# Will this change to a Trainium2 kernel pass its check?

The kernel runs 3 model parts in a row (stable3, qwenmoe, mobilellm) on the 8 cores of one Trainium2 chip. It is written with Tile and Bass and kept as a source tree under src/, which a build step joins into one file. The check builds it, runs it in the instruction-level simulator with the race detector on, and compares the outputs with a reference. The source before the change passes.

## The change

~~~diff
--- a/src/schedule.py
+++ b/src/schedule.py
@@ -17,7 +17,7 @@
 def loads(ins):
     b = qwenmoe_config.loads_down(ins, "b", qwenmoe_config.B)
     return (stable3_config.loads(ins) + qwenmoe_config.loads_in(ins) + qwenmoe_config.loads_down(ins, "a", qwenmoe_config.A)
-            + stable3_rest.loads(ins) + mobilellm_config.loads_project(ins) + mobilellm_config.loads_past(ins, "k") + b[:1]
+            + stable3_rest.loads(ins) + b[:1] + mobilellm_config.loads_project(ins) + mobilellm_config.loads_past(ins, "k")
             + mobilellm_config.loads_past(ins, "v") + b[1:3] + mobilellm_config.loads_out(ins) + b[3:] + mobilellm_config.loads_mlp(ins))
 def run(tc, ins, outs):
     kit = Kit(tc, ins, outs)
@@ -36,16 +36,16 @@
     vectors.spread(kit)
     head.run(kit)
     x.at("h2").slots_to_all(mem["ht2"], mem["h2t"])
-    qwenmoe.run(kit, "qw_down_b0")
+    qwenmoe.run(kit, "mo_k")
     x.at("y1 parts").features_to_owners(mem["gotf"], mem["part2"], MINE, hold=True)
     stable3_rest.run(kit)
+    qwenmoe.rest(kit, (0,))
     x.at("row parts").rows_to_owners((mem["got2"], mem["part2"], 0, 1152), (mem["got_o"], mem["part_o"], 0, 512))
 def third_layer(kit, mem, x):
     nc, outs = kit.nc, kit.outs
     project.run(kit, "mo_up")
     x.at("qkv parts").sequences_to_owners(mem["gq"], mem["pq"])
     keys.run(kit)
-    qwenmoe.rest(kit, (0,))
     attend.run(kit)
     x.at("mix").slots_to_all(mem["mt_all"], mem["mt"])
     qwenmoe.rest(kit, (1, 2))
--- a/src/stable3/rest.py
+++ b/src/stable3/rest.py
@@ -2,7 +2,6 @@
 from src.common.lines import section
 from src.common.products import along
 from src.common.stream import Load
-from src.common.warm import warm
 from src.stable3.config import HID, MAIN
 BANK = 3
 def loads(ins):
@@ -19,6 +18,5 @@
             mms = along(kit, [ps], mem["hid1"][:HID[i], i, :], [w[:HID[i], i, :]], False, i == 6)
         stream.free(mms[-1], "st_rest")
         shown = deal(kit, [(freed, stream.count_of("st_rest"), mem["part_o"][:], ps)])
-        warm(kit, 0, 7)
-        ends(sec, shown, mem["x_all"], mem["hid1"], mem["tab16"], mem["gain2"], mem["part_o"], mem.bank[0], mem.bank[BANK])
+        ends(sec, shown, mem["x_all"], mem["hid1"], mem["tab16"], mem["part_o"], mem.bank[BANK])
 
~~~

## Review

The diff moves the load b[:1] ahead of the mobilellm_config project loads, moves qwenmoe.rest(kit, (0,)) behind stable3_rest.run, and drops warm with gain2 and bank[0] from the ends call. What does src/schedule.py run around these hunks, and in which order?

~~~text
$ cat -n src/schedule.py | sed -n '1,75p'
1	from concourse.engine_type import EngineType
2	from src.common import consts, outputs, vectors
3	from src.common.arena import Arena
4	from src.common.exchange import Exchange, mine_pieces, row_pieces
5	from src.common.kit import Kit
6	from src.common.lines import Line
7	from src.common.stream import Stream
8	from src.mobilellm import attend, finish, keys, mlp, out, project
9	from src.mobilellm import config as mobilellm_config
10	from src.mobilellm.config import MINE
11	from src.qwenmoe import config as qwenmoe_config
12	from src.qwenmoe import head
13	from src.qwenmoe import layer as qwenmoe
14	from src.stable3 import config as stable3_config
15	from src.stable3 import layer as stable3
16	from src.stable3 import rest as stable3_rest
17	def loads(ins):
18	    b = qwenmoe_config.loads_down(ins, "b", qwenmoe_config.B)
19	    return (stable3_config.loads(ins) + qwenmoe_config.loads_in(ins) + qwenmoe_config.loads_down(ins, "a", qwenmoe_config.A)
20	            + stable3_rest.loads(ins) + mobilellm_config.loads_project(ins) + mobilellm_config.loads_past(ins, "k") + b[:1]
21	            + mobilellm_config.loads_past(ins, "v") + b[1:3] + mobilellm_config.loads_out(ins) + b[3:] + mobilellm_config.loads_mlp(ins))
22	def run(tc, ins, outs):
23	    kit = Kit(tc, ins, outs)
24	    mem = kit.mem = Arena(kit.nc)
25	    kit.lines = {name: Line(tc, name) for name in ("xin", "tab", "vin", "small", "place", "pe", "act", "dve", "pool")}
26	    with mem.stack, tc.manual_schedule(engines={EngineType.Pool, EngineType.SP}), Exchange(kit) as x:
27	        kit.stream = Stream(kit, loads(ins))
28	        consts.embed(kit)
29	        first_layer(kit, mem, x)
30	        second_layer(kit, mem, x)
31	        third_layer(kit, mem, x)
32	def first_layer(kit, mem, x):
33	    stable3.run(kit, "qw_up31")
34	    x.at("y0 parts").rows_to_owners((mem["got1"], mem["part1"], 0, 2048))
35	def second_layer(kit, mem, x):
36	    vectors.spread(kit)
37	    head.run(kit)
38	    x.at("h2").slots_to_all(mem["ht2"], mem["h2t"])
39	    qwenmoe.run(kit, "qw_down_b0")
40	    x.at("y1 parts").features_to_owners(mem["gotf"], mem["part2"], MINE, hold=True)
41	    stable3_rest.run(kit)
42	    x.at("row parts").rows_to_owners((mem["got2"], mem["part2"], 0, 1152), (mem["got_o"], mem["part_o"], 0, 512))
43	def third_layer(kit, mem, x):
44	    nc, outs = kit.nc, kit.outs
45	    project.run(kit, "mo_up")
46	    x.at("qkv parts").sequences_to_owners(mem["gq"], mem["pq"])
47	    keys.run(kit)
48	    qwenmoe.rest(kit, (0,))
49	    attend.run(kit)
50	    x.at("mix").slots_to_all(mem["mt_all"], mem["mt"])
51	    qwenmoe.rest(kit, (1, 2))
52	    outputs.rows(kit, "y1a", "got2", 0, 3, 384, 1)
53	    outputs.rows(kit, "y0r", "got_o", 0, 1, 512, 7)
54	    out.run(kit, "mo_down")
55	    x.at("h4").mine_to_all(mem["h4a"], mem["h4b"], mem["pay"], mem["ss_row"], mem["ss_all"])
56	    qwenmoe.rest(kit, (3,))
57	    mlp.run(kit)
58	    x.at("rest parts").rows_to_owners((mem["got2"], mem["part2"], 1152, 2048))
59	    x.at("rows").to_rank0(row_pieces(mem["out0"], mem["y0"], 4, 512) + row_pieces(mem["out0"], mem["y0r"], 1, 512, 2048)
60	                          + row_pieces(mem["out1"], mem["y1a"], 3, 384))
61	    x.at("mlp parts").features_to_owners(mem["got4"], mem["part4"], MINE)
62	    nc.sync.dma_start(out=outs[0][:, :], in_=mem["out0"][:])
63	    nc.sync.dma_start(out=outs[1][:, 0:1152], in_=mem["out1"][:])
64	    outputs.rows(kit, "y1b", "got2", 1152, 2, 448, 6)
65	    x.at("rest rows").to_rank0(row_pieces(mem["out1b"], mem["y1b"], 2, 448))
66	    finish.run(kit)
67	    x.at("y2 rows").to_rank0(mine_pieces(mem["out2"], mem["y2"], MINE))
68	    nc.sync.dma_start(out=outs[1][:, 1152:], in_=mem["out1b"][:])
69	    nc.sync.dma_start(out=outs[2][:, :], in_=mem["out2"][:])
~~~

The order is printed: run, "y1 parts" with hold=True, stable3_rest.run, "row parts" from part2 columns 0 to 1152, while rest (0,) came after keys.run. The moved call is qwenmoe.rest in src/qwenmoe/layer.py, imported at line 13. What do run and rest issue there, and what does the string argument of run do?

~~~text
$ cat -n src/qwenmoe/layer.py | sed -n '1,60p'
1	from src.common.evacuate import ends
2	from src.common.lines import section
3	from src.common.warm import warm
4	from src.qwenmoe import down, experts
5	from src.qwenmoe.config import A, B, DOWN_A, DOWN_B, EXPERTS
6	def run(kit, upto):
7	    nc, mem, lines = kit.nc, kit.mem, kit.lines
8	    with section(kit, "qwenmoe") as sec:
9	        for name in ("sparse", "kt"):
10	            sec.ends(lines["pool"], lines["pool"].inc(nc.gpsimd.memset(mem[name][:], 0.0)), mem[name])
11	        kit.stream.issue(upto)
12	        down.seed(kit, DOWN_A, A)
13	        read, hid = [(0, lines["dve"].entry)] * 2, [lines["dve"].entry]
14	        for e in range(EXPERTS):
15	            experts.matmuls(kit, e, [] if e < 2 else [(lines["act"], read[e][0]), (lines["dve"], read[e][1])])
16	            silu, done, shown = experts.hidden(kit, e, read[e][1], hid[e])
17	            read.append((silu, done))
18	            hid.append(shown)
19	        done = down.matmuls(kit, "a", DOWN_A, A, hid[1:])
20	        shown = down.store(kit, DOWN_A, A, done, mem["part2"])
21	        warm(kit, 7, 2)
22	        ends(sec, shown, *(mem[t] for t in ("ht2", "silu2", "tmp2", "hid2", "gates", "part2", "place", "y0", "gain2", "tab16")), *mem.bank)
23	def rest(kit, some):
24	    mem, freed = kit.mem, kit.lines["freed"]
25	    with section(kit, f"qw_rest{some[0]}") as sec:
26	        if 0 in some:
27	            down.seed(kit, DOWN_B, B)
28	        done = down.matmuls(kit, "b", DOWN_B, B, experts=some)
29	        tensors = [mem["hid2"], *(mem.bank[b] for b in DOWN_B)] + [mem["place"], mem["y0"]] * (0 in some)
30	        shown = [(freed, freed.total)]
31	        if 3 in some:
32	            shown = down.store(kit, DOWN_B, B, done, mem["part2"])
33	            tensors.append(mem["part2"])
34	        ends(sec, shown, *tensors)
~~~

Layer lines 6 to 34 show that run passes its string to kit.stream.issue(upto) at line 11 before down.seed and the experts, and that rest with 0 seeds DOWN_B and stores only with 3. The diff changes that string to "mo_k". Does issue in src/common/stream.py stop before or after the named load, and what wait guards each issue, free and wait?

~~~text
$ cat -n src/common/stream.py | sed -n '1,75p'
1	from dataclasses import dataclass, field
2	from src.common.arena import RING, size_of
3	from src.common.kit import BF16
4	from src.common.lines import Line
5	SEMS = 16
6	@dataclass
7	class Load:
8	    name: str
9	    shape: list
10	    pieces: object
11	    tensor: object = None
12	    ready: int = 0
13	    line: object = None
14	    after: int = -1
15	    dmas: list = field(default_factory=list)
16	class Stream:
17	    def __init__(self, kit, loads):
18	        self.kit, self.loads, self.issued, self.released = kit, loads, 0, 0
19	        self.by_name = {ld.name: ld for ld in loads}
20	        self.lines = [Line(kit.tc, f"load{i}") for i in range(SEMS)]
21	        for line in self.lines:
22	            kit.lines[line.name] = line
23	        self.freed = kit.lines["freed"] = Line(kit.tc, "freed")
24	        self.plan()
25	    def plan(self):
26	        at, spans, counts = 0, [], [0] * SEMS
27	        for i, ld in enumerate(self.loads):
28	            n = size_of(ld.shape, BF16)
29	            if at + n > RING:
30	                at = 0
31	            ld.tensor = self.kit.mem.put(f"w{i}", ld.shape, BF16, self.kit.mem.ring_at + at)
32	            ld.after = max([i - SEMS] + [k for k, (a, b) in enumerate(spans) if a < at + n and at < b])
33	            spans.append((at, at + n))
34	            at += n
35	            ld.line, ld.dmas = self.lines[i % SEMS], ld.pieces(ld.tensor)
36	            counts[i % SEMS] += 16 * len(ld.dmas)
37	            ld.ready = counts[i % SEMS]
38	        for i in range(1, len(self.loads)):
39	            self.loads[i].after = max(self.loads[i].after, self.loads[i - 1].after)
40	    def issue(self, upto, hold=None):
41	        sync = self.kit.nc.sync
42	        if hold:
43	            hold[0].wait(sync, hold[1])
44	        last = self.loads.index(self.by_name[upto])
45	        while self.issued <= last:
46	            ld = self.loads[self.issued]
47	            if ld.after >= 0:
48	                self.freed.wait(sync, ld.after + 1)
49	            for dst, src in ld.dmas:
50	                count = ld.line.inc(sync.dma_start(out=dst, in_=src), 16)
51	            assert count == ld.ready
52	            self.issued += 1
53	    def wait(self, engine, name):
54	        ld = self.by_name[name]
55	        ld.line.wait(engine, ld.ready)
56	        return ld.tensor
57	    def free(self, inst, name):
58	        assert self.loads[self.released].name == name, (name, self.loads[self.released].name)
59	        self.released += 1
60	        self.freed.inc(inst)
61	    def count_of(self, name):
62	        return self.loads.index(self.by_name[name]) + 1
63	    def begin(self):
64	        self.first = self.released, self.issued
65	    def ends(self, sec):
66	        for i in range(self.first[0], self.released):
67	            sec.ends(self.freed, i + 1, self.loads[i].tensor)
68	        for ld in self.loads[max(self.released, self.first[1]):self.issued]:
69	            sec.ends(ld.line, ld.ready, ld.tensor)
~~~

Issue goes through the named load inclusively, each DMA after freed reaches after+1 (stream lines 44 to 50), and free asserts list order (line 58). Open hazards: SP blocking on a free, free order, DOWN_B banks against st_rest bank 3 and later users, lifetimes of place, y0, hid2, and gain2 and bank[0] no longer ended. From layer lines 27 and 28, which banks, tiles and waits does src/qwenmoe/down.py use?

~~~text
$ cat -n src/qwenmoe/down.py | sed -n '1,60p'
1	from src.common.evacuate import deal
2	from src.common.products import along
3	from src.qwenmoe.config import EXPERTS, HID
4	def pieces(cols):
5	    out = []
6	    for i, (first, width) in enumerate(cols):
7	        a = first
8	        while a < first + width:
9	            end = min(first + width, (a // 512 + 1) * 512)
10	            out.append((i, a - first, a // 512, a % 512, end - a))
11	            a = end
12	    return out
13	def seed(kit, banks, cols):
14	    mem, seen = kit.mem, set()
15	    for i, at, n, src, width in pieces(cols):
16	        along(kit, [mem.bank[banks[i]][:96, at:at + width]], mem["place"][:, n, :], [mem["y0"][:, src:src + width]], i not in seen, False)
17	        seen.add(i)
18	def matmuls(kit, part, banks, cols, hid_ready=None, experts=range(EXPERTS)):
19	    nc, mem, pe, stream = kit.nc, kit.mem, kit.lines["pe"], kit.stream
20	    base, done = cols[0][0], []
21	    for e in experts:
22	        load = f"qw_down_{part}{e}"
23	        w = stream.wait(nc.tensor, load)
24	        if hid_ready:
25	            kit.lines["dve"].wait(nc.tensor, hid_ready[e])
26	        def some(m, blocks, stop=False):
27	            outs = [mem.bank[banks[i]][:96, 0:cols[i][1]] for i in blocks]
28	            rows = [w[:HID[m], m, cols[i][0] - base:cols[i][0] - base + cols[i][1]] for i in blocks]
29	            return along(kit, outs, mem["hid2"][:HID[m], 3 * e + m, :], rows, False, stop)
30	        if e < EXPERTS - 1:
31	            mm = [some(m, range(len(cols))) for m in range(3)][-1][-1]
32	        else:
33	            for i in range(len(cols)):
34	                mm = [some(m, [i], m == 2) for m in range(3)][-1][-1]
35	                done += [(pe, pe.inc(mm))] if i < len(cols) - 1 else [(kit.lines["freed"], stream.count_of(load))]
36	        stream.free(mm, load)
37	    return done
38	def store(kit, banks, cols, done, dst):
39	    return deal(kit, [(line, count, dst[:, a:a + width], kit.mem.bank[b][:96, 0:width]) for (line, count), (a, width), b in zip(done, cols, banks)])
~~~

Layer line 5 imports A, B, DOWN_A and DOWN_B from src/qwenmoe/config.py, and the diff shows BANK = 3 in src/stable3/rest.py. Which PSUM banks, by number or name, does each file across src use?

~~~text
$ grep -rnE 'bank\[|BANK|DOWN_[AB]\b|BANKS|mem\.bank' src
src/qwenmoe/down.py:16:        along(kit, [mem.bank[banks[i]][:96, at:at + width]], mem["place"][:, n, :], [mem["y0"][:, src:src + width]], i not in seen, False)
src/qwenmoe/down.py:27:            outs = [mem.bank[banks[i]][:96, 0:cols[i][1]] for i in blocks]
src/qwenmoe/down.py:39:    return deal(kit, [(line, count, dst[:, a:a + width], kit.mem.bank[b][:96, 0:width]) for (line, count), (a, width), b in zip(done, cols, banks)])
src/qwenmoe/experts.py:11:        spots = [Spot(mem.bank[bank], rows, 96 * m) for m, rows in enumerate(HID)]
src/qwenmoe/experts.py:24:    g, u = mem.bank[GATE[e % 2]], mem.bank[UP[e % 2]]
src/qwenmoe/config.py:14:DOWN_A, DOWN_B = (4, 5, 6), (5, 6)
src/qwenmoe/layer.py:5:from src.qwenmoe.config import A, B, DOWN_A, DOWN_B, EXPERTS
src/qwenmoe/layer.py:12:        down.seed(kit, DOWN_A, A)
src/qwenmoe/layer.py:19:        done = down.matmuls(kit, "a", DOWN_A, A, hid[1:])
src/qwenmoe/layer.py:20:        shown = down.store(kit, DOWN_A, A, done, mem["part2"])
src/qwenmoe/layer.py:22:        ends(sec, shown, *(mem[t] for t in ("ht2", "silu2", "tmp2", "hid2", "gates", "part2", "place", "y0", "gain2", "tab16")), *mem.bank)
src/qwenmoe/layer.py:27:            down.seed(kit, DOWN_B, B)
src/qwenmoe/layer.py:28:        done = down.matmuls(kit, "b", DOWN_B, B, experts=some)
src/qwenmoe/layer.py:29:        tensors = [mem["hid2"], *(mem.bank[b] for b in DOWN_B)] + [mem["place"], mem["y0"]] * (0 in some)
src/qwenmoe/layer.py:32:            shown = down.store(kit, DOWN_B, B, done, mem["part2"])
src/qwenmoe/head.py:16:            mm = fold(kit, mem.bank[b], kit.c16["fold12"][:96, :], parts, 256)
src/qwenmoe/head.py:17:            jobs.append((pe, pe.inc(mm), y0[:, 256 * half:256 * half + 256], mem.bank[b][:, 0:256]))
src/qwenmoe/head.py:22:        summed = pe.inc(nc.tensor.matmul(mem.bank[SUM][:, 0:1], lhsT=kit.c32["same32"], rhs=st[:, 40:41], start=True, stop=True))
src/qwenmoe/head.py:24:        rstd = inv_root(kit, st[:, 42:43], mem.bank[SUM][:, 0:1], st[:, 41:42], D)
src/qwenmoe/head.py:36:             *(mem.bank[b] for b in (*FOLD, SUM, *FLIP)))
src/stable3/down.py:7:        along(kit, [mem.bank[b][:96, :]], kit.c16["eighth"][:96, 0:96], [mem["x_all"][:, 512 * n:512 * n + 512]], True, False)
src/stable3/down.py:15:        mms = along(kit, [mem.bank[b][:96, :] for b in DOWN], mem["hid1"][:HID[i], i, :],
src/stable3/down.py:22:    return deal(kit, [(line, count, mem["part1"][:, 512 * n:512 * n + 512], mem.bank[DOWN[n]][:96, :]) for n, (line, count) in enumerate(done)],
src/stable3/layer.py:33:                sec.ends(line, line.total, mem.bank[b])
src/stable3/rest.py:7:BANK = 3
src/stable3/rest.py:16:        ps = mem.bank[BANK][:96, :]
src/stable3/rest.py:23:        ends(sec, shown, mem["x_all"], mem["hid1"], mem["tab16"], mem["gain2"], mem["part_o"], mem.bank[0], mem.bank[BANK])
src/stable3/gate_up.py:5:    return [Spot(mem.bank[banks[m // 4]], HID[m], 96 * (m % 4)) for m in range(7)]
src/stable3/gate_up.py:37:        ready = silu(kit, part, mem.bank[GATE[bank]][:rows, cols], freed, stream.count_of("st_gate4"))
src/stable3/gate_up.py:40:        out += [times(kit, dst, part, mem.bank[UP[bank]][:rows, cols], (kit.lines["act"], ready), up)] * (b - a)
src/mobilellm/queries.py:12:        mm = fold(kit, mem.bank[b], sel, [gq[:, 384 * c + 192 * half:384 * c + 192 * half + 192] for c in range(4)], 192)
src/mobilellm/queries.py:13:        jobs.append((pe, pe.inc(mm), qk[:, 192 * half:192 * half + 192], mem.bank[b][:, 0:192]))
src/mobilellm/queries.py:15:    nc.tensor.matmul(mem.bank[SS][:32, 0:1], lhsT=kit.c32["fold6"][:48, 0:32], rhs=squares, start=True, stop=True)
src/mobilellm/queries.py:16:    summed = pe.inc(nc.tensor.matmul(mem.bank[SS][:108, 1:2], lhsT=kit.c32["rows18"][:48, :], rhs=squares, start=True, stop=True))
src/mobilellm/queries.py:17:    v_folded = pe.inc(nc.tensor.matmul(mem.bank[V][0:32, 0:384], lhsT=sel, rhs=gq[:, 1536:1920], start=True, stop=True))
src/mobilellm/queries.py:22:    inv_root(kit, st[:108, 47:48], mem.bank[SS][:108, 1:2], st[:108, 45:46], 1152)
src/mobilellm/queries.py:23:    return inv_root(kit, st[:32, 46:47], mem.bank[SS][:32, 0:1], st[:32, 44:45], 1152)
src/mobilellm/queries.py:32:    turned = pe.inc(nc.tensor.matmul(mem.bank[ROT][:, 0:72], lhsT=mem["turn"][:], rhs=mem["qt"][:].rearrange("p j c b -> p (j c b)"),
src/mobilellm/queries.py:34:    rot = mem.bank[ROT][:, 0:72].rearrange("p (j c b) -> p j c b", j=3, c=4)
src/mobilellm/queries.py:49:    kit.lines["act"].inc(nc.scalar.activation(out=mem["v_new"][:], in_=mem.bank[V][0:32, 0:384], func=ACT.Copy, scale=st[0:32, 46:47]))
(88 lines in all)
~~~

DOWN_A is (4, 5, 6) and DOWN_B (5, 6); run lists the whole bank among its ends, and down.py line 16 overwrites banks 5 and 6 in seed. The bank listing was cut at 40 of 88 lines, so mobilellm users are incomplete. Which constants under src/mobilellm name banks 5 and 6, and what names and shapes do its Load entries, mo_k included, have?

~~~text
$ grep -rnE '^[A-Z][A-Z_0-9, ]* = |Load\(|issue\(|def run|bank\[[0-9]' src/mobilellm
src/mobilellm/config.py:2:D, MINE = 1152, 144
src/mobilellm/config.py:3:SEQ, GROUPS, HEADS, E = 6, 6, 3, 64
src/mobilellm/config.py:4:PAIRS = SEQ * GROUPS // 2
src/mobilellm/config.py:5:PITCH = 134
src/mobilellm/config.py:6:KEYS = 193
src/mobilellm/config.py:7:NEW = 96
src/mobilellm/config.py:8:TILES = 9
src/mobilellm/config.py:9:HID = 3
src/mobilellm/config.py:10:ROWS_MINE = [(0, 128), (128, 16)]
src/mobilellm/config.py:11:PROJECT = (0, 1, 2, 3, 4)
src/mobilellm/config.py:12:XT, SQ = 7, 7
src/mobilellm/config.py:13:SPARE = 4
src/mobilellm/config.py:14:KEY_FLIP = (0, 1)
src/mobilellm/config.py:15:QK, V, SS, FLIP, ROT, SCORES, MIX, PN = (0, 3), 1, 2, 4, 7, 0, 2, 1
src/mobilellm/config.py:25:    return [Load("mo_qkv", [128, 2, 1920], pieces)]
src/mobilellm/config.py:28:    return [Load(f"mo_{name}", [96, 36, 128], lambda t: [(t[:], src)])]
src/mobilellm/config.py:31:    return [Load("mo_o", [128, TILES, MINE], lambda t: [(t[:], src)])]
src/mobilellm/config.py:37:        out.append(Load(f"mo_{name}", [128, TILES, 384], lambda t, main=main, rest=rest: [(t[:, 0:8, :], main), (t[:, 8, :], rest)]))
src/mobilellm/config.py:39:    return out + [Load("mo_down", [128, HID, D], lambda t: [(t[:], wd)])]
src/mobilellm/mlp.py:9:GATE, UP, SUM, SCALE, DOWN = 0, 1, 2, 3, (4, 7, 2)
src/mobilellm/mlp.py:51:def run(kit):
src/mobilellm/project.py:44:def run(kit, upto):
src/mobilellm/project.py:49:        stream.issue(upto, hold=(kit.lines["pe"], folded))
src/mobilellm/finish.py:3:SUM = 0
src/mobilellm/finish.py:4:def run(kit):
src/mobilellm/attend.py:31:def run(kit):
src/mobilellm/out.py:4:OUT, SUM = 3, 4
src/mobilellm/out.py:5:def run(kit, upto):
src/mobilellm/out.py:17:                    stream.issue(upto, hold=(pe, pe.inc(mm)))
src/mobilellm/keys.py:5:def run(kit):
~~~

Also open are the order of the list and the lifetime of the tiles. In src/common/arena.py, imported at stream line 2, where is RING set and which lines name hid2, place, y0, part2, part_o, gain2, tab16 and x_all?

~~~text
$ grep -rnE 'RING|ring_at|put\(|def |AT = |"(hid2|place|y0|part2|part_o|gain2|tab16|x_all|hid1)"' src/common/arena.py
5:    "tab32": ([128, WIDTH], F32), "tab16": ([128, WIDTH], BF16), "place": ([128, 4, 96], BF16), "minus_half": ([128, 12], F32),
6:    "stat": ([128, 64], F32), "x_all": ([96, 2560], BF16), "vec_in": ([10, 512], BF16), "rows": ([4, 864], BF16), "gates_in": ([96, 3], BF16), "vec1f": ([128, 2, 20], F32),
7:    "hid1": ([128, 7, 96], BF16), "y0": ([128, 512], BF16), "gain2": ([128, 512], BF16), "gates": ([128, 3, 96], F32),
8:    "hid2": ([128, 12, 96], BF16), "part2": ([96, 2048], BF16), "part_o": ([96, 512], BF16),
31:RING = 112 * 1024
32:def size_of(shape, dtype):
38:    def __init__(self, nc):
43:            self.put(name, shape, dtype, at)
47:                self.put(name, shape, dtype, at + offset)
49:        self.ring_at = at
50:        self.total = at + RING
53:    def put(self, name, shape, dtype, at):
56:    def __getitem__(self, name):
~~~

The mobilellm constants print no 5 or 6 as a bank, but warm calls there are unseen; arena line 31 sets RING = 112 * 1024, and line 5 onward names the tiles. down.seed writes banks 5 and 6 with no printed wait. What loads and warm calls exist over src?

~~~text
$ grep -rnE 'warm\(kit|Load\(|^[AB] = |^(HID|EXPERTS|[A-Z_0-9, ]+) = .*|def (section|ends|deal|wait|inc)' src
src/qwenmoe/experts.py:4:PARTS = ((128, 0, 192), (96, 192, 288))
src/qwenmoe/config.py:2:D, F = 2048, 352
src/qwenmoe/config.py:3:EXPERTS = 4
src/qwenmoe/config.py:4:J = 2
src/qwenmoe/config.py:5:TILES = 16
src/qwenmoe/config.py:6:CHUNKS = TILES // J
src/qwenmoe/config.py:7:HID = [128, 128, 96]
src/qwenmoe/config.py:8:FOLD, SUM, FLIP = (0, 1), 2, (3, 4)
src/qwenmoe/config.py:9:GATE, UP = (0, 2), (1, 3)
src/qwenmoe/config.py:10:HALVES = 2
src/qwenmoe/config.py:11:STEP = CHUNKS // HALVES
src/qwenmoe/config.py:12:A = [(0, 384), (384, 384), (768, 384)]
src/qwenmoe/config.py:13:B = [(1152, 448), (1600, 448)]
src/qwenmoe/config.py:14:DOWN_A, DOWN_B = (4, 5, 6), (5, 6)
src/qwenmoe/config.py:24:                out.append(Load(f"qw_{name}{e}{h}", [128, STEP, J * F], lambda t, src=src: [(t[:], src)]))
src/qwenmoe/config.py:35:        out.append(Load(f"qw_down_{part}{e}", [128, 3, end - first], pieces))
src/qwenmoe/layer.py:21:        warm(kit, 7, 2)
src/stable3/config.py:2:D, F = 2560, 864
src/stable3/config.py:3:CHUNKS, J = 5, 4
src/stable3/config.py:4:TILES = CHUNKS * J
src/stable3/config.py:5:HID = [128] * 6 + [96]
src/stable3/config.py:6:GATE, UP = (0, 1), (2, 3)
src/stable3/config.py:7:FLIP = (4, 5, 6, 7)
src/stable3/config.py:8:VEC = 0
src/stable3/config.py:9:DOWN = (4, 5, 6, 7)
src/stable3/config.py:10:MAIN = 2048
src/stable3/config.py:11:PER_LOAD = 2
src/stable3/config.py:17:            out.append(Load(f"st_{name}{c}", [128, J * F], lambda t, w=w: [(t[:], w)]))
src/stable3/config.py:21:        out.append(Load(f"st_down{d}", [128, PER_LOAD, MAIN], lambda t, src=src: [(t[:], src)]))
src/stable3/config.py:22:    out.append(Load("st_down3", [96, 1, MAIN], lambda t: [(t[:, 0, :], wd[768:864, 0:MAIN])]))
src/stable3/rest.py:7:BANK = 3
src/stable3/rest.py:11:    return [Load("st_rest", [128, 7, 512], lambda t: [(t[:, 0:6, :], src), (t[:96, 6, :], wd[768:864, MAIN:])])]
src/stable3/rest.py:22:        warm(kit, 0, 7)
src/mobilellm/config.py:2:D, MINE = 1152, 144
src/mobilellm/config.py:3:SEQ, GROUPS, HEADS, E = 6, 6, 3, 64
src/mobilellm/config.py:4:PAIRS = SEQ * GROUPS // 2
src/mobilellm/config.py:5:PITCH = 134
src/mobilellm/config.py:6:KEYS = 193
src/mobilellm/config.py:7:NEW = 96
src/mobilellm/config.py:8:TILES = 9
(94 lines in all)
~~~

The hazard of seed against the readers of banks 5 and 6 depends on section and Line from src/common/lines.py, imported at layer line 2. What does opening a section do with each line and with the tensors of ends?

~~~text
$ cat -n src/common/lines.py | sed -n '1,70p'
1	from contextlib import contextmanager
2	class Line:
3	    def __init__(self, tc, name):
4	        self.sem = tc.alloc_semaphore(name)
5	        self.name = name
6	        self.total = 0
7	        self.entry = 0
8	    def inc(self, inst, n=1):
9	        inst.then_inc(self.sem, n)
10	        self.total += n
11	        return self.total
12	    def wait(self, engine, count):
13	        engine.wait_ge(self.sem, max(0, count - self.entry))
14	class Section:
15	    def __init__(self):
16	        self.done = {}
17	    def ends(self, line, count, *tensors):
18	        self.done.setdefault((line.sem, count - line.entry), []).extend(t[:] for t in tensors)
19	@contextmanager
20	def section(kit, name):
21	    for line in kit.lines.values():
22	        line.entry = line.total
23	    kit.stream.begin()
24	    sec = Section()
25	    with kit.tc.tile_critical(name=name, done=sec.done):
26	        yield sec
27	        kit.stream.ends(sec)
28	        for line in kit.lines.values():
29	            if line.total > line.entry:
30	                sec.done.setdefault((line.sem, line.total - line.entry), [])
~~~

Section lines 20 to 30 rebase each line to its entry and hand the tensors of ends to tile_critical. Loads now read give sizes for the ring; warm calls in mobilellm stayed cut off. Which bank indices that are variables or literals, warm calls or whole-bank ends appear in src/mobilellm, where banks 5 and 6 now stay live through project and keys?

~~~text
$ grep -rnE 'bank\[[a-z0-9]|warm\(|\*mem\.bank|in (enumerate|zip)\(.*(PROJECT|FLIP|QK|SPARE)|for b in|free\(|stream\.wait\(' src/mobilellm
src/mobilellm/queries.py:11:    for half, b in enumerate(QK):
src/mobilellm/queries.py:12:        mm = fold(kit, mem.bank[b], sel, [gq[:, 384 * c + 192 * half:384 * c + 192 * half + 192] for c in range(4)], 192)
src/mobilellm/queries.py:13:        jobs.append((pe, pe.inc(mm), qk[:, 192 * half:192 * half + 192], mem.bank[b][:, 0:192]))
src/mobilellm/mlp.py:21:        w = stream.wait(nc.tensor, f"mo_{name}")
src/mobilellm/mlp.py:25:                mm = across(kit, [Spot(mem.bank[b], 128, 48 * m, 48)], [w[:, k, 128 * m:128 * m + 128]], h, k == 0, k == TILES - 1)
src/mobilellm/mlp.py:26:        stream.free(mm, f"mo_{name}")
src/mobilellm/mlp.py:36:    scaled = [times(kit, mem[f"{name}4"][:].rearrange("p (m t) -> p m t", m=HID), mem.bank[b][:, 0:144].rearrange("p (m t) -> p m t", m=HID), r3,
src/mobilellm/mlp.py:42:    w = stream.wait(nc.tensor, "mo_down")
src/mobilellm/mlp.py:47:            mms = along(kit, [mem.bank[b][:48, 0:384]], mem["hid4"][:, m, :], [w[:, m, 384 * c:384 * c + 384]], m == 0, m == HID - 1)
src/mobilellm/mlp.py:49:    stream.free(mms[-1], "mo_down")
src/mobilellm/mlp.py:56:        warm(kit, SPARE, 1)
src/mobilellm/mlp.py:60:        ends(sec, shown, *(mem[t] for t in names), *(mem.bank[b] for b in (GATE, UP, SUM, SCALE, *DOWN)))
src/mobilellm/project.py:27:    w = stream.wait(nc.tensor, "mo_qkv")
src/mobilellm/project.py:30:    for c, b in enumerate(PROJECT):
src/mobilellm/project.py:40:            mms = along(kit, [mem.bank[b][:48, 0:384]], mem["xg"][:rows, i, :], [rhs], i == 0, i == 1)
src/mobilellm/project.py:42:    stream.free(mms[-1], "mo_qkv")
src/mobilellm/project.py:50:        warm(kit, SPARE, 3)
src/mobilellm/project.py:52:        jobs = [(*at, pq[:, 384 * c:384 * c + 384], mem.bank[b][:48, 0:384]) for c, (at, b) in enumerate(zip(done, PROJECT))]
src/mobilellm/project.py:57:             *(mem.bank[b] for b in (*PROJECT, XT)))
src/mobilellm/attend.py:7:    v = stream.wait(nc.tensor, "mo_v")
src/mobilellm/attend.py:23:    stream.free(mm, "mo_v")
src/mobilellm/attend.py:41:        ends(sec, mix(kit, shown), *(mem[t] for t in names), *(mem.bank[b] for b in {*QK, V, SS, FLIP, ROT, SCORES, MIX, PN}))
src/mobilellm/softmax.py:14:    warm(kit, ROT, 5)
src/mobilellm/out.py:11:        w = stream.wait(nc.tensor, "mo_o")
src/mobilellm/out.py:18:        stream.free(mm, "mo_o")
src/mobilellm/out.py:36:        for b in (OUT, SUM):
src/mobilellm/out.py:37:            sec.ends(dve, done, mem.bank[b])
src/mobilellm/keys.py:8:        raw = stream.wait(nc.tensor, "mo_k")
src/mobilellm/keys.py:22:                stream.free(op, "mo_k")
src/mobilellm/keys.py:30:        ends(sec, shown, mem["kt"], mem["tab16"], *(mem.bank[b] for b in KEY_FLIP))
~~~

Mobilellm indices printed are its constants, with warm on SPARE and ROT, so 5 and 6 have no printed user there. One remaining ordering is that of "y1 parts" with hold=True in schedule line 40 against the section rest0 that now precedes "row parts". In src/common/exchange.py, imported at schedule line 4, what does hold change, and what does the wait of an exchange name?

~~~text
$ grep -rnE 'hold|held|section|tile_critical|wait|\.ends|def |gpsimd|nc\.sync|freed' src/common/exchange.py
11:    def __init__(self, kit):
15:    def __enter__(self):
19:    def __exit__(self, *what):
21:    def at(self, name):
24:    def broadcast(self, dst, src, **pattern):
26:    def expect(self, count, hold=False):
27:        self.cc.wait_inc(self.came, count, acquire=[t[:] for t in self.tensors], block_collective=hold)
28:    def rows_to_owners(self, *blocks):
35:    def features_to_owners(self, dst, src, width, hold=False):
36:        self.expect(self.broadcast(dst[:], src[0:48, 0:CORES * width], rearrange="R q (S n) -> S q R n", sizes={"n": width}), hold)
37:    def sequences_to_owners(self, dst, src):
39:    def slots_to_all(self, dst, src):
42:    def mine_to_all(self, slots, stack, pay, row, rows):
47:    def to_rank0(self, pieces):
59:def row_pieces(out, src, blocks, width, first=0):
60:    def place(half, n):
63:def mine_pieces(out, src, width):
64:    def place(n):
~~~

Exchange lines 27 and 36 pass hold as block_collective of the wait that follows the broadcast; those lines name no bank and no freed wait. Section rest0 carries no printed wait of its own before down.seed, so the tile_critical call of lines.py line 25 decides. In docs, what is said of the order between critical sections and of done?

~~~text
$ grep -rnE 'tile_critical|critical (section|block)|critical.*(order|semaphore|done)|done=' docs
(library or docs, not printed)
~~~

The docs/ lines on critical sections, in 02-tile.md, say that a value in done= is relative to the start of its section, which lets one semaphore serve several sections, and that with done= part of the ordering is Tile's work and part the kernel's. The Tile source, the body of warm and the ends helper were not read. With the ring worked out from the printed shapes, does the changed kernel pass the check?

## Verdict

1. Change: b0 is listed after st_rest, rest (0,) runs after stable3_rest, and warm is dropped there.
2. Free order: stream.py line 58 asserts list order. The frees become st_rest, b0, mo_qkv, mo_k, mo_v, which matches the new list. Closed.
3. SP blocking: with two bytes per element and the usual nesting of loads (likely), st_rest ends at 108032, b0 (5376) takes 108032 to 113408, and mo_qkv (7680) wraps to 0. mo_k at 7680 to 16896 overlaps loads 18 and 19; index 37 minus 16 gives after 21. Loads 14 to 29 are the expert inputs, likely freed inside qwenmoe.run, so issue can finish. The old bound at index 37 was also 21.
4. Banks: rest0 writes 5 and 6. stable3_rest uses 3; the printed mobilellm constants and warm calls use 0 to 4 and 7. Closed on those lines.
5. Readers of banks 5 and 6 in down.store: run lists every bank in ends (layer line 22), so Tile likely orders seed behind them; the Tile source was not read.
6. place, y0 and hid2 are read earlier than before; b0's arrival is in stream ends (lines 68 and 69). Exchange passes hold on as block_collective (exchange.py lines 27 and 36).
7. Still open: the body of warm, likely the reader of gain2 and writer of bank 0, was not read. The weightiest risk is step 5, and it likely holds.

Forecast: passes.

## The check

~~~text
tile_stack_stable3_qwenmoe_mobilellm.py: 37 modules, 1311 lines
Relative error of output 0 in the simulator: 3.066e-03
Relative error of output 1 in the simulator: 4.716e-03
Relative error of output 2 in the simulator: 6.289e-03
1 passed
~~~

## What the pass rests on

The changed kernel passed, with output 1 at a relative error of 4.716e-03. Its new condition is that no section between rest0 and the store of rest (3,) overwrites banks 5 and 6, now also across project and keys; config gives KEY_FLIP = (0, 1). What does src/mobilellm/keys.py write into those banks, in which rows, columns and type, and what reads it?

~~~text
$ cat -n src/mobilellm/keys.py | sed -n '1,40p'
1	from src.common.evacuate import deal, ends
2	from src.common.kit import BF16
3	from src.common.lines import section
4	from src.mobilellm.config import E, KEY_FLIP, NEW, PAIRS
5	def run(kit):
6	    nc, mem, pe, stream = kit.nc, kit.mem, kit.lines["pe"], kit.stream
7	    with section(kit, "mo_keys") as sec:
8	        raw = stream.wait(nc.tensor, "mo_k")
9	        shown = []
10	        for n, first in enumerate(range(0, PAIRS, 5)):
11	            pairs = range(first, min(PAIRS, first + 5))
12	            ps = mem.bank[KEY_FLIP[n % 2]][:].bitcast(BF16)
13	            if n >= 2:
14	                shown[n - 2][0].wait(nc.tensor, shown[n - 2][1])
15	            for i in pairs:
16	                for half in range(2):
17	                    at = 192 * (i - first) + 96 * half
18	                    for g in range(2):
19	                        op = nc.tensor.transpose(ps[64 * g:64 * g + 64, at:at + 96], raw[:, 2 * i + g, E * half:E * half + E],
20	                                                 kit.c16["ident"][:96, 0:96], tile_position=(0, 64 * g))
21	            if i == PAIRS - 1:
22	                stream.free(op, "mo_k")
23	                done = (kit.lines["freed"], stream.count_of("mo_k"))
24	            else:
25	                done = (pe, pe.inc(op))
26	            m = len(pairs)
27	            src = ps[:, 0:192 * m].rearrange("p (i h s) -> p i h s", i=m, h=2)
28	            dst = mem["kt"][:, first:first + m, 0:2 * (NEW + 1)].rearrange("p i (h s) -> p i h s", h=2)[:, :, :, 0:NEW]
29	            shown += deal(kit, [(*done, dst, src)], ("dve", "act")[n % 2])
30	        ends(sec, shown, mem["kt"], mem["tab16"], *(mem.bank[b] for b in KEY_FLIP))
~~~

The banks named by KEY_FLIP matter to any other user of the name. Where in src is KEY_FLIP read, and how are the bank tensors allocated?

~~~text
$ grep -rnE 'KEY_FLIP|alloc_psum|psum|bank =|self\.bank' src
src/stable3/gate_up.py:38:        up = (kit.lines["pe"], up_done) if bank == 0 else (freed, stream.count_of("st_up4"))
src/mobilellm/config.py:14:KEY_FLIP = (0, 1)
src/mobilellm/keys.py:4:from src.mobilellm.config import E, KEY_FLIP, NEW, PAIRS
src/mobilellm/keys.py:12:            ps = mem.bank[KEY_FLIP[n % 2]][:].bitcast(BF16)
src/mobilellm/keys.py:30:        ends(sec, shown, mem["kt"], mem["tab16"], *(mem.bank[b] for b in KEY_FLIP))
src/common/arena.py:52:        self.bank = [self.stack.enter_context(nc.psum_tensor(f"bank{i}", [128, 512], F32)) for i in range(8)]
src/common/vectors.py:30:    rows, c16, c32, bank = mem["rows"], kit.c16, kit.c32, mem.bank
~~~

keys.py lines 12 to 20 transpose BF16 keys into the KEY_FLIP banks, and lines 27 to 30 copy them out and end those banks; KEY_FLIP appears in config.py line 14 and keys.py only. Arena line 52 gives eight banks of [128, 512] F32. What does the check print once bank 5, seeded by rest0 before keys, also serves the key transposes?

The safety of the move rests on keys leaving alone banks 5 and 6, which now hold unfinished sums from rest0 until rest (3,). KEY_FLIP (0, 1) guards that. With (0, 5), keys.py lines 12 to 20 overwrite bank 5 after y0 and expert 0 were summed there. Both writers run on nc.tensor, and the readers are covered by ends, so no race should likely appear; columns 1152 to 1600 of output 1, B[0], should be wrong. Before the move, seed came after keys.

~~~diff
--- a/src/mobilellm/config.py
+++ b/src/mobilellm/config.py
@@ -11,7 +11,7 @@
 PROJECT = (0, 1, 2, 3, 4)
 XT, SQ = 7, 7
 SPARE = 4
-KEY_FLIP = (0, 1)
+KEY_FLIP = (0, 5)
 QK, V, SS, FLIP, ROT, SCORES, MIX, PN = (0, 3), 1, 2, 4, 7, 0, 2, 1
 def loads_project(ins):
     def pieces(t):
~~~

Wrong values are likely: output 1 should fail with a relative error far above 4.716e-03, through columns 1152 to 1600, while outputs 0 and 2 should stay near 3.066e-03 and 6.289e-03; no race, deadlock or NaN is likely.

~~~text
tile_stack_stable3_qwenmoe_mobilellm.py: 37 modules, 1311 lines
Relative error of output 0 in the simulator: 3.066e-03
Relative error of output 1 in the simulator: 4.040e-01
Relative error of output 2 in the simulator: 6.289e-03
E   AssertionError: relative error 4.040331e-01 > 2e-2 in output 1
E   assert 0.40403311246957657 < 0.02
1 failed
~~~

## Why

With the move, qwenmoe.rest(kit, (0,)) stands ahead of project and keys: it seeds banks 5 and 6 (DOWN_B) from place and y0 and adds expert 0, and down.store reads the sums out in rest (3,). The change passed with KEY_FLIP at (0, 1), which leaves both banks alone. With (0, 5), keys.py transposed keys into bank 5 between seed and store, and the error of output 1 rose from 4.716e-03 to 4.040e-01, while outputs 0 and 2 kept theirs. This bears out the key banks alone; the list order, the SP waits on freed and the dropped warm were not isolated, and (0, 5) was not run with the old order. In these runs, output 1 held where keys left bank 5 alone between seed and store, and failed where keys wrote it there.

Read before the verdict: src/schedule.py:1-75, src/qwenmoe/layer.py:1-60, src/common/stream.py:1-75, src/qwenmoe/down.py:1-60, src/common/lines.py:1-70.
